# Will this change to a Trainium2 kernel pass its check?

The kernel runs 3 model parts in a row (whispe, codegen350, persimmon) on the 8 cores of one Trainium2 chip. It is written with Tile and Bass and kept as a source tree under src/, which a build step joins into one file. The check builds it, runs it in the instruction-level simulator with the race detector on, and compares the outputs with a reference. The source before the change passes.

## The change

~~~diff
--- a/src/common/planner.py
+++ b/src/common/planner.py
@@ -52,5 +52,6 @@
     ordered, length = order(ops, pools)
     for op in ordered:
         op.emit()
+    print("PLAN", len(ops), round(length, 1))
     return length
 
--- a/src/common/softmax.py
+++ b/src/common/softmax.py
@@ -12,7 +12,7 @@
     nc = kit.nc
     nc.vector.reciprocal(rec[:], total)
     nc.vector.tensor_tensor(out, mixed, rec[:].to_broadcast(list(mixed.shape)), ALU.mult)
-def prepare(kit, name, memset):
+def prepare(kit, name, memset, other=None):
     live = kit.live
     live.q = [kit.sb(f"{name}.q{h}") for h in range(2)]
     live.k = [kit.sb(f"{name}.k{h}") for h in range(2)]
@@ -21,6 +21,6 @@
         memset(t[0][HEAD:P, :], 0.0)
         memset(t[1][0:HEAD, :], 0.0)
     for h, at in enumerate(EXTRA):
-        memset(live.k[h][at : at + 1, :], 1.0)
-    memset(live.v[:, :, :, HEAD : HEAD + 1], 1.0)
+        (other or memset)(live.k[h][at : at + 1, :], 1.0)
+    (other or memset)(live.v[:, :, :, HEAD : HEAD + 1], 1.0)
 
--- a/src/whispe/begin.py
+++ b/src/whispe/begin.py
@@ -7,7 +7,7 @@
 def loads(kit, first, rest):
     nc = kit.nc
     norm_a.load(kit)
-    first.load(nc.sync)
+    first.load(nc.scalar)
     kit.stream.pump(1)
     b_v = kit.live.b_v = kit.sb("whispe.b_v")
     kit.stream.fetch(b_v, [(b_v[:], kit.ins["whispe_b_v"][:].partition_broadcast(128))], nc.sync)
@@ -19,8 +19,8 @@
     out_proj.load(kit)
     kit.stream.pump(AHEAD - 4)
 def run(kit, first):
-    softmax.prepare(kit, "whispe", kit.nc.vector.memset)
-    ops = [Op(PE, 0.4, lambda: first.turn(0), ready=5.5)]
+    softmax.prepare(kit, "whispe", kit.nc.vector.memset, kit.nc.gpsimd.memset)
+    ops = [Op(PE, 0.4, lambda: first.turn(0), ready=5.5, rank=1.5)]
     for j in range(BLOCKS):
         block = norm_a.Block(kit, j)
         ops += block.ops(ops[:1])
--- a/src/whispe/norm_a.py
+++ b/src/whispe/norm_a.py
@@ -5,7 +5,7 @@
 PER = BLOCK // P
 BANKS = ((4, 5), (6, 7))
 ON_ACT = (1, 3)
-FIRST, NEXT = 3.0, 0.8
+FIRST, NEXT = 3.4, 0.9
 def load(kit):
     x, nc = kit.ins["whispe_x"], kit.nc
     kit.live.x = [kit.sb("whispe.x") for _ in range(TILES)]
@@ -22,19 +22,19 @@
             out = self.block.banks()[k // 4][:, k % 4, t * P : (t + 1) * P]
             self.kit.nc.tensor.transpose(out, self.n[:, k * P : (k + 1) * P], self.kit.consts.eye)
     def ops(self):
-        norm, x, n, at = self.norm, self.x[:], self.n[:], FIRST + NEXT * self.t
+        norm, x, n, at, rank = self.norm, self.x[:], self.n[:], FIRST + NEXT * self.t, self.t
         if self.t in ON_ACT:
-            a = Op(ACT, act(WIDTH), lambda: norm.total(x, n), ready=at)
-            b = Op(POOL, 0.2, lambda: norm.center_sum(WIDTH), [a])
-            c = Op(ACT, act(WIDTH), lambda: norm.squares(x, n), [b])
-            d = Op(POOL, 0.3, lambda: norm.spread(WIDTH), [c])
-            out, last, center = [a, b, c, d], d, Op(ACT, act(WIDTH), lambda: norm.center_act(n, x))
+            a = Op(ACT, act(WIDTH), lambda: norm.total(x, n), [], rank, ready=at)
+            b = Op(POOL, 0.2, lambda: norm.center_sum(WIDTH), [a], rank)
+            c = Op(ACT, act(WIDTH), lambda: norm.squares(x, n), [b], rank)
+            d = Op(POOL, 0.3, lambda: norm.spread(WIDTH), [c], rank)
+            out, last, center = [a, b, c, d], d, Op(ACT, act(WIDTH), lambda: norm.center_act(n, x), [], rank)
         else:
-            last = Op(DVE, 1.55, lambda: norm.stats(halves(x)), ready=at)
-            out, center = [last], Op(DVE, 0.5, lambda: norm.center(n, x))
-        root = Op(POOL, 0.75, norm.root, [last])
+            last = Op(DVE, 1.55, lambda: norm.stats(halves(x)), [], rank, ready=at)
+            out, center = [last], Op(DVE, 0.5, lambda: norm.center(n, x), [], rank)
+        root = Op(POOL, 0.75, norm.root, [last], rank)
         center.after = [root]
-        self.flipped = Op(PE, 0.7, self.flip, [center])
+        self.flipped = Op(PE, 0.9, self.flip, [center], rank)
         return out + [root, center, self.flipped]
 class Block:
     def __init__(self, kit, j):
@@ -54,6 +54,6 @@
     def ops(self, needs):
         out = [op for t in self.tiles for op in t.ops()]
         flips = [t.flipped for t in self.tiles]
-        self.puts = [Op(DVE if k // 4 else ACT, dve(BLOCK) if k // 4 else act(BLOCK), lambda k=k: self.put(k), flips + needs) for k in range(KT)]
+        self.puts = [Op(DVE if k // 4 else ACT, dve(BLOCK) if k // 4 else act(BLOCK), lambda k=k: self.put(k), flips + needs, PER * self.j + 1) for k in range(KT)]
         return out + self.puts
 
--- a/src/whispe/qkv.py
+++ b/src/whispe/qkv.py
@@ -35,8 +35,8 @@
 def ops(kit, j, needs):
     out = []
     for i in (Q, K):
-        out += Projection(kit, i, j * BLOCK, BLOCK).ops(needs, 1)
+        out += Projection(kit, i, j * BLOCK, BLOCK).ops(needs, 2 * j + 2)
     for t in range(BLOCK // P):
-        out += Projection(kit, V, j * BLOCK + t * P, P).ops(needs, 2)
+        out += Projection(kit, V, j * BLOCK + t * P, P).ops(needs, 2 * j + 3)
     return out
 
~~~

## Review

The diff moves the ones memsets in prepare to gpsimd, sends first.load to the scalar queue and gives ranks to the ops in norm_a. From the hunk in src/whispe/begin.py: what do loads and run do in order, and what are AHEAD and the ops that follow?

~~~text
$ cat -n src/whispe/begin.py | sed -n '1,45p'
1	from src.codegen350 import angles
2	from src.common import planner, softmax
3	from src.common.planner import PE, Op
4	from src.whispe import norm_a, out_proj, qkv
5	from src.whispe.config import BLOCKS
6	AHEAD = 9
7	def loads(kit, first, rest):
8	    nc = kit.nc
9	    norm_a.load(kit)
10	    first.load(nc.sync)
11	    kit.stream.pump(1)
12	    b_v = kit.live.b_v = kit.sb("whispe.b_v")
13	    kit.stream.fetch(b_v, [(b_v[:], kit.ins["whispe_b_v"][:].partition_broadcast(128))], nc.sync)
14	    kit.stream.pump(2)
15	    kit.consts.load_rest(kit)
16	    rest.load(nc.sync)
17	    angles.load(kit, nc.sync)
18	    kit.stream.pump(2)
19	    out_proj.load(kit)
20	    kit.stream.pump(AHEAD - 4)
21	def run(kit, first):
22	    softmax.prepare(kit, "whispe", kit.nc.vector.memset)
23	    ops = [Op(PE, 0.4, lambda: first.turn(0), ready=5.5)]
24	    for j in range(BLOCKS):
25	        block = norm_a.Block(kit, j)
26	        ops += block.ops(ops[:1])
27	        ops += qkv.ops(kit, j, block.puts)
28	    planner.emit(ops, {"proj": len(qkv.BANKS)})
~~~

Lines 9-20 of src/whispe/begin.py showed that first.load follows norm_a.load and precedes stream.pump(1), and line 23 uses first.turn(0) as a PE op that is handed on as ops[:1]. Next from the planner hunk: how does order use rank, ready, after and pools, and can ranks block a slot?

~~~text
$ cat -n src/common/planner.py | sed -n '1,57p'
1	from collections import defaultdict
2	from dataclasses import dataclass, field
3	PE, ACT, DVE, POOL, SP, NET = "PE", "ACT", "DVE", "POOL", "SP", "NET"
4	HOP = 0.08
5	def pe(*columns):
6	    return sum(n / 1950 + 0.01 for n in columns)
7	def act(n, count=1):
8	    return count * (0.2 + n * 0.00083)
9	def dve(n, count=1):
10	    return count * (0.08 + n * 0.00104)
11	def net(megabytes):
12	    return 3.5 + 3 * megabytes
13	@dataclass(eq=False)
14	class Op:
15	    engine: str
16	    cost: float
17	    emit: object
18	    after: list = field(default_factory=list)
19	    rank: float = 0.0
20	    patience: float = 0.0
21	    pool: str = None
22	    frees: list = field(default_factory=list)
23	    ready: float = 0.0
24	def order(ops, pools):
25	    end, busy, takes, freed_by = {}, defaultdict(float), defaultdict(list), {}
26	    for op in ops:
27	        for taker in op.frees:
28	            freed_by[taker] = op
29	    left, out = list(ops), []
30	    def start(op):
31	        if any(a not in end for a in op.after):
32	            return None
33	        at = max([busy[op.engine], op.ready] + [end[a] + (HOP if a.engine != op.engine else 0.0) for a in op.after])
34	        if op.pool and len(takes[op.pool]) >= pools[op.pool]:
35	            last = freed_by[takes[op.pool][-pools[op.pool]]]
36	            if last not in end:
37	                return None
38	            at = max(at, end[last] + HOP)
39	        return at
40	    while left:
41	        starts = [(at + op.patience, op.rank, at, i) for i, op in enumerate(left) if (at := start(op)) is not None]
42	        assert starts, "the stage's work waits for itself"
43	        _, _, at, i = min(starts)
44	        op = left.pop(i)
45	        end[op] = busy[op.engine] = at + op.cost
46	        if op.pool:
47	            takes[op.pool].append(op)
48	        out.append((at, op))
49	    out.sort(key=lambda x: x[0])
50	    return [op for _, op in out], max(end.values())
51	def emit(ops, pools):
52	    ordered, length = order(ops, pools)
53	    for op in ordered:
54	        op.emit()
55	    return length
~~~

The diff gives norm_a ops ranks by tile and the puts rank PER * j + 1. From the diff's hunk in src/whispe/norm_a.py: which tiles and banks do the norm ops share between tiles?

~~~text
$ cat -n src/whispe/norm_a.py | sed -n '1,60p'
1	from src.common.dims import ACTF, ALU, BF16, BLOCK, KT, P, WIDTH
2	from src.common.norms import Norm, halves
3	from src.common.planner import ACT, DVE, PE, POOL, Op, act, dve
4	from src.whispe.config import TILES
5	PER = BLOCK // P
6	BANKS = ((4, 5), (6, 7))
7	ON_ACT = (1, 3)
8	FIRST, NEXT = 3.0, 0.8
9	def load(kit):
10	    x, nc = kit.ins["whispe_x"], kit.nc
11	    kit.live.x = [kit.sb("whispe.x") for _ in range(TILES)]
12	    for t, tile in enumerate(kit.live.x):
13	        kit.stream.fetch(tile, [(tile[:], x[t * P : (t + 1) * P, :])], nc.scalar if t % 2 else nc.sync)
14	    kit.live.h = kit.sb("whispe.h")
15	class Tile:
16	    def __init__(self, kit, t, block):
17	        self.kit, self.t, self.block, self.x = kit, t, block, kit.live.x[t]
18	        self.norm, self.n = Norm(kit, "whispe.ln", 0, P), kit.sb("whispe.n")
19	    def flip(self):
20	        t = self.t % PER
21	        for k in range(KT):
22	            out = self.block.banks()[k // 4][:, k % 4, t * P : (t + 1) * P]
23	            self.kit.nc.tensor.transpose(out, self.n[:, k * P : (k + 1) * P], self.kit.consts.eye)
24	    def ops(self):
25	        norm, x, n, at = self.norm, self.x[:], self.n[:], FIRST + NEXT * self.t
26	        if self.t in ON_ACT:
27	            a = Op(ACT, act(WIDTH), lambda: norm.total(x, n), ready=at)
28	            b = Op(POOL, 0.2, lambda: norm.center_sum(WIDTH), [a])
29	            c = Op(ACT, act(WIDTH), lambda: norm.squares(x, n), [b])
30	            d = Op(POOL, 0.3, lambda: norm.spread(WIDTH), [c])
31	            out, last, center = [a, b, c, d], d, Op(ACT, act(WIDTH), lambda: norm.center_act(n, x))
32	        else:
33	            last = Op(DVE, 1.55, lambda: norm.stats(halves(x)), ready=at)
34	            out, center = [last], Op(DVE, 0.5, lambda: norm.center(n, x))
35	        root = Op(POOL, 0.75, norm.root, [last])
36	        center.after = [root]
37	        self.flipped = Op(PE, 0.7, self.flip, [center])
38	        return out + [root, center, self.flipped]
39	class Block:
40	    def __init__(self, kit, j):
41	        self.kit, self.j, self.ps = kit, j, None
42	        self.tiles = [Tile(kit, t, self) for t in range(PER * j, PER * (j + 1))]
43	    def banks(self):
44	        if not self.ps:
45	            self.ps = [self.kit.ps("whispe.turn", [b], (P, 4, BLOCK), dtype=BF16) for b in BANKS[self.j % 2]]
46	        return self.ps
47	    def put(self, k):
48	        nc, out = self.kit.nc, self.kit.live.h[:, k, self.j * BLOCK : (self.j + 1) * BLOCK]
49	        src, g, b = self.ps[k // 4][:, k % 4, :], self.kit.vecs.col("whispe_g_a", k), self.kit.vecs.col("whispe_b_a", k)
50	        if k // 4:
51	            nc.vector.tensor_scalar(out, src, g, b, ALU.mult, ALU.add)
52	        else:
53	            nc.scalar.activation(out, src, ACTF.Identity, bias=b, scale=g)
54	    def ops(self, needs):
55	        out = [op for t in self.tiles for op in t.ops()]
56	        flips = [t.flipped for t in self.tiles]
57	        self.puts = [Op(DVE if k // 4 else ACT, dve(BLOCK) if k // 4 else act(BLOCK), lambda k=k: self.put(k), flips + needs) for k in range(KT)]
58	        return out + self.puts
~~~

src/common/planner.py:41-49 showed that rank settles only equal starts plus patience, and src/whispe/norm_a.py:6 and 45 give the turn banks 4 and 5 to even blocks and 6 and 7 to odd ones. From the qkv hunk in the diff: which banks do the projections take, what frees a bank, and which ops carry the ranks 2 * j + 2 and 2 * j + 3?

~~~text
$ cat -n src/whispe/qkv.py | sed -n '1,45p'
1	from src.common.dims import ACTF, ALU, BLOCK, HEAD, KT, P
2	from src.common.planner import ACT, DVE, PE, Op, act, dve, pe
3	from src.common.softmax import ROWS
4	BANKS = (0, 1, 2, 3)
5	Q, K, V = range(3)
6	class Projection:
7	    def __init__(self, kit, i, at, n):
8	        self.kit, self.i, self.span = kit, i, slice(at, at + n)
9	        self.t = at // P
10	    def matmuls(self):
11	        nc, h, w = self.kit.nc, self.kit.live.h, self.kit.stream.get("whispe.qkv")
12	        n = self.span.stop - self.span.start
13	        self.ps = self.kit.ps("whispe.proj", BANKS, (P, 2, HEAD) if self.i == V else (P, n))
14	        for k in range(KT):
15	            weight, tokens = w[:, (self.i * KT + k) * P : (self.i * KT + k + 1) * P], h[:, k, self.span]
16	            lhs, rhs = (tokens, weight) if self.i == V else (weight, tokens)
17	            nc.tensor.matmul(self.ps[:], lhsT=lhs, rhs=rhs, start=k == 0, stop=k == KT - 1)
18	    def put(self, h):
19	        nc, live, (lo, hi) = self.kit.nc, self.kit.live, ROWS[h]
20	        dst, bias = (live.q, "whispe_b_q") if self.i == Q else (live.k, "whispe_b_k")
21	        out, src, col = dst[h][lo:hi, self.span], self.ps[lo:hi, :], self.kit.vecs.col(bias)[lo:hi, :]
22	        if h:
23	            nc.vector.tensor_scalar(out, src, col, None, ALU.add)
24	        else:
25	            nc.scalar.activation(out, src, ACTF.Identity, bias=col)
26	    def put_values(self):
27	        bias = self.kit.live.b_v[:].rearrange("p (h e) -> p h e", h=2)
28	        self.kit.nc.vector.tensor_tensor(self.kit.live.v[:, self.t, :, :HEAD], self.ps[:], bias, ALU.add)
29	    def ops(self, needs, rank):
30	        n = self.span.stop - self.span.start
31	        mm = Op(PE, pe(*[n] * KT), self.matmuls, needs, rank, pool="proj")
32	        if self.i == V:
33	            return [mm, Op(DVE, dve(P), self.put_values, [mm], rank, frees=[mm])]
34	        return [mm] + [Op(DVE if h else ACT, dve(n) if h else act(n), lambda h=h: self.put(h), [mm], rank, frees=[mm]) for h in range(2)]
35	def ops(kit, j, needs):
36	    out = []
37	    for i in (Q, K):
38	        out += Projection(kit, i, j * BLOCK, BLOCK).ops(needs, 1)
39	    for t in range(BLOCK // P):
40	        out += Projection(kit, V, j * BLOCK + t * P, P).ops(needs, 2)
41	    return out
~~~

src/whispe/begin.py:10 and 23 call first.load and first.turn, and src/whispe/norm_a.py:49 reads kit.vecs.col; the class behind first is not yet shown. Where in src/ are load, turn, pump, fetch and the memsets of the prepare function defined or called?

~~~text
$ grep -rnE 'def (load|turn|pump|fetch|col|prepare|sb|ps|loads)\b|softmax\.prepare|begin\.(loads|run)|\.pump\(|gpsimd\.memset|\.turn\(' src
src/schedule.py:35:    begin.loads(kit, *groups)
src/schedule.py:36:    begin.run(kit, groups[0])
src/schedule.py:38:    groups[1].turn(0)
src/common/kit.py:10:    def sb(self, name):
src/common/kit.py:12:    def ps(self, name, banks, shape, **kw):
src/common/vecs.py:13:    def load(self, queue):
src/common/vecs.py:19:    def turn(self, bank):
src/common/vecs.py:26:    def col(self, name, k=0):
src/common/vecs.py:39:    def col(self, name, k=0):
src/common/stream.py:20:    def fetch(self, tile, pairs, queue, gate=None):
src/common/stream.py:28:    def pump(self, count, gate=None):
src/common/softmax.py:15:def prepare(kit, name, memset):
src/common/heads.py:105:    def turn(self):
src/whispe/config.py:13:def loads(ins):
src/whispe/flow.py:19:    kit.stream.pump(9, gate=kit.live.gate1)
src/whispe/flow.py:23:    softmax.prepare(kit, "codegen350", kit.nc.gpsimd.memset)
src/whispe/flow.py:26:        kit.stream.pump(3)
src/whispe/norm_a.py:9:def load(kit):
src/whispe/begin.py:7:def loads(kit, first, rest):
src/whispe/begin.py:11:    kit.stream.pump(1)
src/whispe/begin.py:14:    kit.stream.pump(2)
src/whispe/begin.py:18:    kit.stream.pump(2)
src/whispe/begin.py:20:    kit.stream.pump(AHEAD - 4)
src/whispe/begin.py:22:    softmax.prepare(kit, "whispe", kit.nc.vector.memset)
src/whispe/begin.py:23:    ops = [Op(PE, 0.4, lambda: first.turn(0), ready=5.5)]
src/whispe/out_proj.py:7:def load(kit):
src/whispe/out_proj.py:11:    nc.gpsimd.memset(live.y1[0:OWN, WIDTH:], 0.0)
src/persimmon/config.py:9:def loads(ins):
src/persimmon/flow.py:15:                kit.stream.pump(chunks, gate=kit.live.gate3)
src/build.py:158:def load(name):
src/codegen350/angles.py:5:def load(kit, queue):
src/codegen350/config.py:13:def loads(ins):
src/codegen350/flow.py:24:        kit.stream.pump(4, gate=live.gate2)
src/codegen350/qkv.py:47:    def turn(self):
~~~

src/whispe/qkv.py:34 gives both puts of Q and K frees=[mm], while src/common/planner.py:27-28 keeps one op per taker, and the grep listed load and turn at src/common/vecs.py:13 and 19. What does first.load fill, which bank does turn(0) take, and is its copy-out ordered?

~~~text
$ cat -n src/common/vecs.py | sed -n '1,45p'
1	from src.common.arena import Buf
2	from src.common.dims import BF16, F32, P
3	def bufs(group, first, last):
4	    return [Buf(f"{group}.rows", (P, P), BF16, first, first), Buf(f"{group}.cols", (P, P), F32, first, last), Buf(f"{group}.cols16", (P, P), BF16, first, last)]
5	class Vecs:
6	    def __init__(self, kit, group, names):
7	        self.kit, self.group, self.at, self.n = kit, group, {}, 0
8	        for name in names:
9	            count = kit.ins[name].shape[0] // P
10	            self.at[name] = (self.n, count)
11	            self.n += count
12	        assert self.n <= P
13	    def load(self, queue):
14	        self.rows = self.kit.sb(f"{self.group}.rows")
15	        pairs = []
16	        for name, (at, count) in self.at.items():
17	            pairs.append((self.rows[at : at + count, :], self.kit.ins[name].rearrange("(r c) -> r c", c=P)))
18	        self.kit.stream.fetch(self.rows, pairs, queue)
19	    def turn(self, bank):
20	        nc, n = self.kit.nc, self.n
21	        ps = self.kit.ps("vecs.turn", [bank], (P, P), dtype=BF16)
22	        nc.tensor.transpose(ps[:, :n], self.rows[:n, :], self.kit.consts.eye[:n, :n])
23	        self.cols, self.cols16 = self.kit.sb(f"{self.group}.cols"), self.kit.sb(f"{self.group}.cols16")
24	        nc.vector.tensor_copy(self.cols[:, :n], ps[:, :n])
25	        nc.vector.tensor_copy(self.cols16[:, :n], ps[:, :n])
26	    def col(self, name, k=0):
27	        at, count = self.at[name]
28	        assert k < count
29	        return self.cols[:, at + k : at + k + 1]
30	    def span(self, name):
31	        at, count = self.at[name]
32	        return self.cols[:, at : at + count]
33	    def col16(self, name, k=0):
34	        at, _ = self.at[name]
35	        return self.cols16[:, at + k : at + k + 1]
36	class Groups:
37	    def __init__(self, groups):
38	        self.home = {name: g for g in groups for name in g.at}
39	    def col(self, name, k=0):
40	        return self.home[name].col(name, k)
41	    def span(self, name):
42	        return self.home[name].span(name)
43	    def col16(self, name, k=0):
44	        return self.home[name].col16(name, k)
~~~

The grep listed fetch and pump at src/common/stream.py:20 and 28, and the listing of src/whispe/norm_a.py showed its fetch call at line 13, on nc.scalar for odd tiles. Which queue do pump and fetch use, do they count or wait on a semaphore, and does moving first.load to nc.scalar change such a count?

~~~text
$ cat -n src/common/stream.py | sed -n '1,60p'
1	from dataclasses import dataclass
2	from src.common.arena import Buf
3	from src.common.dims import BF16, P
4	from src.common.order import wait_for
5	SLOT = 4096
6	SLOTS = 16
7	SEMS = 12
8	TICKS = 16
9	@dataclass
10	class Load:
11	    name: str
12	    last: str
13	    views: list
14	def bufs(loads, first):
15	    return [Buf(f"ring{s}", (P, SLOT), BF16, first, loads[s::SLOTS][-1].last) for s in range(SLOTS)]
16	class Stream:
17	    def __init__(self, kit, loads):
18	        self.kit, self.slots, self.loads, self.next, self.ring = kit, {}, loads, 0, 0
19	        self.sems = [kit.tc.alloc_semaphore(f"stream{i}") for i in range(SEMS)]
20	    def fetch(self, tile, pairs, queue, gate=None):
21	        sem = self.sems[self.ring % SEMS]
22	        self.ring += 1
23	        with self.kit.tc.tile_critical(name="fetch", done={(sem, TICKS * len(pairs)): [tile[:]]}) as section:
24	            for out, view in pairs:
25	                queue.dma_start(out=out, in_=view).then_inc(sem, TICKS)
26	        if gate is not None:
27	            wait_for(self.kit, section, gate, "the exchange has the DMA engines")
28	    def pump(self, count, gate=None):
29	        for load in self.loads[self.next : self.next + count]:
30	            slot, at, pairs = self.kit.arena.take(f"ring{self.next % SLOTS}"), 0, []
31	            for view in load.views:
32	                n = 1
33	                for x in view.shape[1:]:
34	                    n *= x
35	                dst = slot[:, at : at + n]
36	                if len(view.shape) == 3:
37	                    dst = dst.rearrange("p (a b) -> p a b", a=view.shape[1])
38	                pairs.append((dst, view))
39	                at += n
40	            assert at <= SLOT, load.name
41	            self.fetch(slot, pairs, self.kit.nc.sync, gate)
42	            gate = None
43	            self.slots[load.name] = slot
44	            self.next += 1
45	    def get(self, name):
46	        return self.slots[name]
~~~

The grep listed sb and ps at src/common/kit.py:10 and 12, which src/whispe/qkv.py:13 and src/whispe/norm_a.py:45 call for banks. What does ps do with several banks?

~~~text
$ cat -n src/common/kit.py | sed -n '1,50p'
1	from types import SimpleNamespace
2	from src.common.arena import Arena
3	from src.common.stream import Stream
4	class Kit:
5	    def __init__(self, tc, ins, outs, bufs, stages, loads):
6	        self.tc, self.nc, self.ins, self.outs = tc, tc.nc, ins, outs
7	        self.arena = Arena(tc, bufs, stages)
8	        self.stream = Stream(self, loads)
9	        self.live = SimpleNamespace()
10	    def sb(self, name):
11	        return self.arena.take(name)
12	    def ps(self, name, banks, shape, **kw):
13	        return self.arena.turn_of(name, banks, shape, **kw)
~~~

The diff sends the ones rows of live.k and the ones column of live.v to gpsimd, while src/whispe/qkv.py:20-28 writes parts of the same tiles. Which rows and columns does prepare set in src/common/softmax.py, and do zeros and ones overlap in the same rows?

~~~text
$ cat -n src/common/softmax.py | sed -n '1,30p'
1	import concourse.mybir as mybir
2	from src.common.dims import ACTF, ALU, HEAD, P
3	ROWS = ((0, HEAD), (HEAD, P))
4	EXTRA = (HEAD, 0)
5	def row_max(kit, out, scores):
6	    kit.nc.vector.tensor_reduce(out, scores, axis=mybir.AxisListType.X, op=ALU.max, negate=True)
7	def max_to_row(kit, ps_row, neg, eye):
8	    kit.nc.tensor.matmul(ps_row, lhsT=neg, rhs=eye, start=True, stop=True)
9	def exp(kit, out, scores, scale):
10	    kit.nc.scalar.activation(out, scores, ACTF.Exp, scale=scale)
11	def divide(kit, out, mixed, total, rec):
12	    nc = kit.nc
13	    nc.vector.reciprocal(rec[:], total)
14	    nc.vector.tensor_tensor(out, mixed, rec[:].to_broadcast(list(mixed.shape)), ALU.mult)
15	def prepare(kit, name, memset):
16	    live = kit.live
17	    live.q = [kit.sb(f"{name}.q{h}") for h in range(2)]
18	    live.k = [kit.sb(f"{name}.k{h}") for h in range(2)]
19	    live.v = kit.sb(f"{name}.v")
20	    for t in (live.q, live.k):
21	        memset(t[0][HEAD:P, :], 0.0)
22	        memset(t[1][0:HEAD, :], 0.0)
23	    for h, at in enumerate(EXTRA):
24	        memset(live.k[h][at : at + 1, :], 1.0)
25	    memset(live.v[:, :, :, HEAD : HEAD + 1], 1.0)
~~~

src/common/stream.py:20-25 gives fetch number r the semaphore r % 12 and counts 16 per pair; its line 41 and src/whispe/begin.py:13 stay on nc.sync. The change as a whole leaves three points to weigh: a reused semaphore reached by another queue, ranks that free a proj bank early, ones over zeros on two engines. How does the library order reused semaphores in tile_critical?

~~~text
$ grep -rnE 'def tile_critical|tile_critical|critical.*(sem|done|wait)|done: |same (queue|semaphore)|semaphore race|SemaphoreRace' lib/concourse
(library or docs, not printed)
~~~

The grep pointed to lib/concourse/tile_rust.pyi:849, where tile_critical is declared with done at line 854, but its hits did not show how a reused semaphore is ordered. From that declaration: what does done promise when two queues increment one semaphore?

~~~text
$ cat -n lib/concourse/tile_rust.pyi | sed -n '845,922p'
(library or docs, not printed)
~~~

The declaration at lib/concourse/tile_rust.pyi:849-855 showed the parameter done and no rule for increments from two queues on one semaphore. From the pages on Tile: what do they say of done, of a semaphore used by more than one section, and of queues that share one?

~~~text
$ grep -rnE 'done=|done\b.*(sem|section|critical)|two queues|different queues|same semaphore|one semaphore|reus.*semaphore' docs
(library or docs, not printed)
~~~

docs/trainium-docs/programming-models/02-tile.md:147 says that done values count from the section's entry and that sections may share a semaphore; line 261 lists such semaphores as tracked processors. These lines did not say whether two queues in flight on one semaphore are ordered, so that hazard is weighed as open. What does the check on the changed kernel report?

## Verdict

1. The change moves the ones memsets to gpsimd and first.load to nc.scalar, and ranks the ops in norm_a and qkv.
2. In src/common/softmax.py:21 and 24 the ones row HEAD of k[0] lies inside zeroed rows HEAD:P; k[1] overlaps in row 0. Before, vector made both writes. Now vector writes first and gpsimd second, so Tile's tracking of the tile likely adds the wait.
3. Ranks settle equal starts (planner.py:41-43). Line 31 still holds back ops with unfinished predecessors, so src/common/vecs.py:23 is emitted before the puts that read cols.
4. qkv.py:34 frees a proj bank twice, but planner.py:28 keeps the last put, on DVE. The ACT put of block 0 has rank 2, and block 1 puts have rank 3 if PER is 2. The next block's matmuls wait for those puts, so a bank is likely not taken early. TILES and BLOCKS were not read.
5. The largest risk is stream.py:21: fetch r and fetch r + 12 share a semaphore. first.load leaves the sync queue, so a later sync fetch on its semaphore now comes from another queue. norm_a.py:13 already puts odd tiles on nc.scalar, and their semaphores likely return on sync in the passing source. Tile likely orders this, but the hazard is open.
6. No hazard was seen to fire; the kernel likely passes.

Forecast: passes.

## The check

~~~text
tile_stack_whispe_codegen350_persimmon.py: 45 modules, 1473 lines
Relative error of output 0 in the simulator: 3.338e-03
Relative error of output 1 in the simulator: 4.806e-03
Relative error of output 2 in the simulator: 5.596e-03
1 passed
~~~

## What the pass rests on

The check passed with relative errors of at most 5.596e-03, so the open hazard of the shared fetch semaphores did not fire, and the output gives no reason. From the earlier hit at docs/trainium-docs/programming-models/02-tile.md:147-160: what must the kernel itself guarantee about done counts, and what does Tile do when sections share a semaphore?

~~~text
$ cat -n docs/trainium-docs/programming-models/02-tile.md | sed -n '132,166p'
(library or docs, not printed)
~~~

The page at docs/trainium-docs/programming-models/02-tile.md:157 says of a semaphore listed in done= that an increment in a section is held until the count of the section before is complete, which for these loads of the core's own answers the sharing question; so the count at src/common/stream.py:23 matters. From src/common/vecs.py:16, which makes one pair per name: how many names does the first group hold, and what values have TILES and BLOCKS?

~~~text
$ grep -rnE 'Vecs\(|Groups\(|^TILES|^BLOCKS|^BLOCK\b|TILES *=|BLOCKS *=|BLOCK *=|EARLY|stream\.fetch\(|nc\.scalar[,)]|whispe_b_q' src
src/schedule.py:32:    groups = [vecs.Vecs(kit, "vecs1", config.COLUMNS), vecs.Vecs(kit, "vecs2", config2.COLUMNS + config3.COLUMNS)]
src/schedule.py:33:    kit.vecs = vecs.Groups(groups)
src/common/dims.py:5:BLOCK = 256
src/common/vecs.py:18:        self.kit.stream.fetch(self.rows, pairs, queue)
src/common/consts.py:44:        kit.stream.fetch(raw, [(raw[:], nc.inline_tensor(PARTS["eye"](), name="eye_table")[:, :])], nc.scalar)
src/common/consts.py:55:        kit.stream.fetch(raw, [(raw[:], table[:, :])], nc.sync)
src/whispe/config.py:4:BLOCKS = TOKENS // BLOCK
src/whispe/config.py:6:TILES = TOKENS // P
src/whispe/norm_a.py:13:        kit.stream.fetch(tile, [(tile[:], x[t * P : (t + 1) * P, :])], nc.scalar if t % 2 else nc.sync)
src/whispe/begin.py:10:    first.load(nc.scalar)
src/whispe/begin.py:13:    kit.stream.fetch(b_v, [(b_v[:], kit.ins["whispe_b_v"][:].partition_broadcast(128))], nc.sync)
src/whispe/out_proj.py:15:    kit.stream.fetch(live.xo, pairs + [(live.xo[ROWS : ROWS + 1, :], row("whispe_b_o"))], nc.sync)
src/whispe/out_proj.py:16:    kit.stream.fetch(live.hi, [(live.hi[ROWS : ROWS + 1, :], row("whispe_b_down"))], nc.sync)
src/whispe/out_proj.py:17:    kit.stream.fetch(live.y0, [(live.y0[ROWS : ROWS + 1, :], row("codegen350_b_down"))], nc.sync)
src/whispe/out_proj.py:18:    kit.stream.fetch(live.y1, [(live.y1[2 * OWN : 2 * OWN + 1, :], row("persimmon_b_down"))], nc.sync)
src/whispe/attend.py:5:EARLY = 2
src/whispe/attend.py:11:    return [(0, EARLY * OWN), (EARLY * OWN, BLOCKS * OWN)]
src/whispe/attend.py:16:        if j + 1 in (EARLY, BLOCKS):
src/whispe/qkv.py:20:        dst, bias = (live.q, "whispe_b_q") if self.i == Q else (live.k, "whispe_b_k")
src/persimmon/finish.py:26:        (nc.sync if n % 2 else nc.scalar).dma_start(out=out, in_=live.y2all[n * OWN : (n + 1) * OWN])
src/codegen350/angles.py:8:    kit.stream.fetch(t, [(t[:, i], view(name)) for i, name in enumerate(("cos", "sin"))], queue)
src/codegen350/config.py:4:BLOCKS = TOKENS // BLOCK
src/codegen350/config.py:6:TILES = TOKENS // P
src/codegen350/plan.py:8:EARLY = "whispe.out"
src/codegen350/plan.py:15:    Buf("codegen350.angles", (P, 2, TILES, ROT // 2), BF16, "whispe.begin", EARLY),
src/codegen350/plan.py:16:    Buf("codegen350.turned", (ROT // 2, 2, TOKENS), BF16, EARLY, EARLY),
src/codegen350/plan.py:17:    Buf("codegen350.cos", (P, TOKENS), BF16, EARLY, RUN),
src/codegen350/plan.py:18:    Buf("codegen350.sin", (P, TOKENS), BF16, EARLY, RUN),
~~~

The grep gave BLOCKS = TOKENS // BLOCK at src/whispe/config.py:4 and TILES at line 6, without the value of TOKENS, and src/schedule.py:32 takes the first group's names from config.COLUMNS. How many names does COLUMNS hold, and how many blocks follow from TOKENS?

~~~text
$ cat -n src/whispe/config.py | sed -n '1,30p'
1	from src.common.dims import AXES, BLOCK, KT, OWN, P
2	from src.common.stream import Load
3	TOKENS = 768
4	BLOCKS = TOKENS // BLOCK
5	ROWS = BLOCKS * OWN
6	TILES = TOKENS // P
7	HIDDEN = 4096
8	CHUNK = 512
9	CHUNKS = HIDDEN // CHUNK
10	SCALE = 0.125
11	SPEC = {f"whispe_w_{x}": (None, AXES) for x in "qkv"} | {f"whispe_b_{x}": (AXES,) for x in "qkv"}
12	COLUMNS = [f"whispe_{x}" for x in ("g_a", "b_a", "b_q", "b_k", "g_m", "b_m", "b_up")]
13	def loads(ins):
14	    k_tiles = lambda name: ins["whispe_" + name].rearrange("(k p) c -> p k c", p=P)
15	    out = [Load("whispe.qkv", "whispe.begin", [k_tiles("w_q"), k_tiles("w_k"), k_tiles("w_v")])]
16	    w_o = k_tiles("w_o")
17	    out += [Load(f"whispe.o{h}", "whispe.out", [w_o[:, h * KT // 2 : (h + 1) * KT // 2, :]]) for h in range(2)]
18	    up, down = k_tiles("w_up"), k_tiles("w_down")
19	    per = CHUNK // P
20	    for c in range(CHUNKS):
21	        out.append(Load(f"whispe.up{c}", "whispe.ffn", [up[:, :, c * CHUNK : (c + 1) * CHUNK]]))
22	        out.append(Load(f"whispe.down{c}", "whispe.ffn", [down[:, c * per : (c + 1) * per, :]]))
23	    return out
~~~

COLUMNS at src/whispe/config.py:12 holds seven names, and TOKENS 768 over BLOCK 256 gives three blocks; so first.load makes seven pairs on one semaphore, with done at 7 * 16 = 112. From the earlier hit at lib/concourse/race_detector.pyi:42: how does the stub relate a SemaphoreRace to a RaceCondition?

~~~text
$ cat -n lib/concourse/race_detector.pyi | sed -n '1,75p'
(library or docs, not printed)
~~~

The same seven pairs matter here: line 166 of docs/trainium-docs/programming-models/02-tile.md opens the list of duties left to the kernel, and its items were not shown. What does that list say of a done value below the full sum of the body's increments?

~~~text
$ cat -n docs/trainium-docs/programming-models/02-tile.md | sed -n '166,192p'
(library or docs, not printed)
~~~

The stub named SemaphoreRace as a kind of RaceCondition but did not show when each is raised; the page's item 1 at line 168 asks for true done values, for a body that on every path adds exactly its largest listed value, and for no other code on the semaphore; by line 161 Tile refuses to compile where it is able to tell that a body's increments miss that value. With the sum kept and rows listed at 16, what should fail?

src/common/stream.py:23 lists vecs1.rows at 7 * 16 = 112, so the PE transpose at src/common/vecs.py:22 waits for all seven loads of first.load, whichever queue issues them. Listing rows at 16, while 112 stays listed without a tile, keeps the section's sum for the semaphore's next user but takes the count from the transpose. The transpose should then start while loads are in flight, and the wait for 16 can be met by any of seven loads, so the race detector should stop the run.

~~~diff
--- a/src/common/stream.py
+++ b/src/common/stream.py
@@ -20,7 +20,7 @@
     def fetch(self, tile, pairs, queue, gate=None):
         sem = self.sems[self.ring % SEMS]
         self.ring += 1
-        with self.kit.tc.tile_critical(name="fetch", done={(sem, TICKS * len(pairs)): [tile[:]]}) as section:
+        with self.kit.tc.tile_critical(name="fetch", done={(sem, TICKS * len(pairs)): [], (sem, TICKS if len(pairs) == 7 else TICKS * len(pairs)): [tile[:]]}) as section:
             for out, view in pairs:
                 queue.dma_start(out=out, in_=view).then_inc(sem, TICKS)
         if gate is not None:
~~~

The build likely accepts the patch, and the simulator likely stops with a SemaphoreRace on the stream semaphore of first.load at the wait of the PE transpose; a plain RaceCondition on vecs1.rows is the second choice.

~~~text
tile_stack_whispe_codegen350_persimmon.py: 45 modules, 1473 lines
E   concourse.bass_interp.WorkerRaceCondition: Worker process crashed during simulation: 1 (exit code 1), 2 (exit code 1), 3 (exit code 1), 4 (exit code 1), 5 (exit code 1), 6 (exit code 1), 7 (exit code 1), 8 (exit code 1)
E   Worker 1 raised bass_rust.SemaphoreRace: PE (I-2907) waits for semaphore $108 stream7 >= 16, which can be met by Activation (I-147) (incremented it to 16) and also by Activation (I-150) (incremented it to 64): on hardware the wait may pass after either.
E   (The other workers' errors are in this exception's `raised`, and on stderr.)
1 failed
~~~

## Why

In the changed kernel first.load issues seven loads into vecs1.rows on nc.scalar, one per name in COLUMNS, and each adds 16 to one stream semaphore. src/common/stream.py:23 lists the tile at 7 * 16 = 112, the full sum, whichever queue issues the loads, and that version passed. With the tile listed at 16 and 112 kept without a tile, the run failed: worker 1 raised SemaphoreRace, since PE's wait for stream7 >= 16 could be met by Activation's increment to 16 or to 64. The runs do not isolate the later reuse of that semaphore, the gpsimd memsets or the new ranks. In these runs vecs1.rows listed at the sum of its seven increments passed, and listed at one load's share it failed, although the full sum stayed listed.

Read before the verdict: src/whispe/begin.py:1-45, src/common/planner.py:1-57, src/whispe/norm_a.py:1-60, src/whispe/qkv.py:1-45, src/common/vecs.py:1-45, src/common/stream.py:1-60, src/common/kit.py:1-50, src/common/softmax.py:1-30, lib/concourse/tile_rust.pyi:845-922.
